# Will this change to a Trainium2 kernel pass its check?

The kernel runs 3 model parts in a row (opt, t5dec, granited) on the 8 cores of one Trainium2 chip. It is written with Tile and Bass and kept as a source tree under src/, which a build step joins into one file. The check builds it, runs it in the instruction-level simulator with the race detector on, and compares the outputs with a reference. The source before the change passes.

## The change

~~~diff
--- a/src/common/heads.py
+++ b/src/common/heads.py
@@ -1,48 +1,59 @@
 from src.common.matmul import turn_columns
 from src.common.names import BF16, P
 from src.common.softmax import softmax
-from src.common.weave import COLUMN, Pe, Wait
+from src.common.weave import COLUMN, Pe, Until, Wait
 HEAD = 64
+HEADS = 4
 SCALE = 0.125
+SOFTMAX = 1.8
 BANK = 512
-def score_views(kit, q, k, rows, pair, width, causal_at):
+def _scores(kit, place, q, k, rows, pair, width, causal_at):
     nc, views = kit.nc, []
     for at in range(0, width, BANK):
         n = min(BANK, width - at)
-        s = kit.arena.att([P, n])
+        s = getattr(kit.arena, place)([P, n])
         nc.tensor.matmul(s[:], lhsT=q[rows, pair, :], rhs=k[rows, pair, at : at + n], start=True, stop=causal_at is None)
         if causal_at is not None:
             nc.tensor.matmul(s[:, causal_at:n], lhsT=kit.const.ident[:], rhs=kit.const.causal[:], start=False, stop=True)
         views.append(s[:])
     return views
-def attend(kit, q, k, values, width, causal_at=None, bias=None):
-    nc = kit.nc
+def _head(kit, head, q, k, values, mix, width, causal_at, finished):
+    pair, hp = divmod(head, 2)
+    rows = slice(hp * HEAD, (hp + 1) * HEAD)
+    banks, blocks = -(-width // BANK), width // P
     small = "_small" if width <= 3 * P else ""
-    together = 2 if width <= BANK else 1
+    place = "acc" if banks > 1 and hp else "att"
+    yield from kit.claim("prob" + small)
+    yield from kit.claim(place, banks)
+    views = _scores(kit, place, q, k, rows, pair, width, causal_at)
+    prob = kit.tile([P, width], BF16, "prob" + small)
+    softmax(kit, views, SCALE, prob[:])
+    yield Pe((width + P) * COLUMN)
+    yield Wait(SOFTMAX + width / 450)
+    kit.release(place, banks)
+    turned = yield from turn_columns(kit, prob[:], blocks, "turn" + small)
+    yield Wait(0.3 + width / 1000)
+    for b in range(blocks):
+        ends = dict(start=b == 0, stop=b == blocks - 1)
+        at = head * HEAD
+        kit.nc.tensor.matmul(mix[rows, pair, :], lhsT=values(b)[:, at : at + HEAD], rhs=turned[:, b, :], **ends)
+    kit.release("prob" + small)
+    finished.append(head)
+    yield Pe(width * COLUMN)
+def attend(kit, rank, q, k, values, width, causal_at=None, bias=None):
+    yield from kit.claim("acc")
+    mix = kit.arena.acc([P, 2, P])
+    finished = []
+    for head in range(HEADS):
+        kit.weave.add(_head(kit, head, q, k, values, mix, width, causal_at, finished), rank + head / 10)
+    yield Until(lambda: len(finished) == HEADS)
     mixed = kit.tile([P, 2, P], BF16, "mixed")
     for pair in range(2):
-        yield from kit.claim("acc")
-        mix = kit.arena.acc([P, P])
-        for first in range(0, 2, together):
-            heads = range(first, first + together)
-            rows = [slice(hp * HEAD, (hp + 1) * HEAD) for hp in heads]
-            groups = [score_views(kit, q, k, r, pair, width, causal_at) for r in rows]
-            probs = [kit.tile([P, width], BF16, "prob" + small) for _ in heads]
-            softmax(kit, groups, SCALE, [p[:] for p in probs])
-            yield Pe(together * (width + P) * COLUMN)
-            yield Wait(2.2 + together * width / 500)
-            for hp, r, prob in zip(heads, rows, probs):
-                turned = yield from turn_columns(kit, prob[:], width // P, "turn" + small)
-                yield Wait(0.3 + width / 1000)
-                at = (2 * pair + hp) * HEAD
-                for b in range(width // P):
-                    ends = dict(start=b == 0, stop=b == width // P - 1)
-                    nc.tensor.matmul(mix[r, :], lhsT=values(b)[:, at : at + HEAD], rhs=turned[:, b, :], **ends)
-                yield Pe(width * COLUMN)
         if bias is None:
-            kit.copy(mixed[:, pair, :], mix[:])
+            kit.copy(mixed[:, pair, :], mix[:, pair, :])
         else:
-            nc.vector.tensor_scalar_add(mixed[:, pair, :], mix[:], bias[:, pair : pair + 1])
-        kit.release("acc")
+            kit.nc.vector.tensor_scalar_add(mixed[:, pair, :], mix[:, pair, :], bias[:, pair : pair + 1])
+    kit.release("acc")
+    yield Wait(0.8)
     return mixed
 
--- a/src/common/kit.py
+++ b/src/common/kit.py
@@ -1,15 +1,16 @@
-from src.common.arena import ACC, PLAN, Arena
+from src.common.arena import ACC, ATT, PLAN, Arena
 from src.common.consts import Consts
 from src.common.names import ACT
-from src.common.weave import Until
+from src.common.weave import Until, Weave
 class Kit:
     def __init__(self, tc, stack):
         self.tc, self.nc = tc, tc.nc
+        self.weave = Weave()
         self.nc.scalar.preload_act_table_set("natural_log_exp_and_others")
         self.arena = Arena(tc, stack)
         self.const = Consts(self.nc, self.arena.const)
         self.busy = {"act": 0.0, "dve": 0.0}
-        self.left = {"acc": ACC[1], "hid": PLAN["hid"][2]}
+        self.left = {"acc": ACC[1], "att": ATT[1]} | {tag: PLAN[tag][2] for tag in ("hid", "prob", "prob_small")}
     def tile(self, shape, dtype, tag):
         return self.arena.tile(shape, dtype, tag)
     def claim(self, tag, count=1):
--- a/src/common/softmax.py
+++ b/src/common/softmax.py
@@ -1,33 +1,27 @@
 from src.common.names import ACT, ALU, AX, F32
-def softmax(kit, groups, scale, probs):
+def softmax(kit, views, scale, prob):
     nc = kit.nc
-    rows = groups[0][0].shape[0]
+    rows, n = views[0].shape[0], len(views)
     column = lambda n=1: kit.tile([rows, n], F32, "col")
-    tops, sums, shifts = [], [], []
-    for views in groups:
-        top = column(len(views))
-        for i, view in enumerate(views):
-            nc.vector.reduce_max(top[:, i : i + 1], view, axis=AX.X)
-        if len(views) > 1:
-            joined = column()
-            nc.vector.reduce_max(joined[:], top[:], axis=AX.X)
-            top = joined
-        shift = column()
-        nc.vector.tensor_scalar(shift[:], top[:], -scale, None, ALU.mult)
-        shifts.append(shift)
-    for views, shift, prob in zip(groups, shifts, probs):
-        total, at = column(len(views)), 0
-        for i, view in enumerate(views):
-            width = view.shape[1]
-            nc.scalar.activation(prob[:, at : at + width], view, ACT.Exp, bias=shift[:, 0:1], scale=scale, accum_out=total[:, i : i + 1])
-            at += width
-        sums.append(total)
-    for views, total, prob in zip(groups, sums, probs):
-        if len(views) > 1:
-            joined = column()
-            nc.vector.reduce_sum(joined[:], total[:], axis=AX.X)
-            total = joined
-        inverse = column()
-        nc.vector.reciprocal(inverse[:], total[:])
-        nc.vector.tensor_scalar(prob, prob, inverse[:, 0:1], None, ALU.mult)
+    top = column(n)
+    for i, view in enumerate(views):
+        nc.vector.reduce_max(top[:, i : i + 1], view, axis=AX.X)
+    if n > 1:
+        joined = column()
+        nc.vector.reduce_max(joined[:], top[:], axis=AX.X)
+        top = joined
+    shift = column()
+    nc.vector.tensor_scalar(shift[:], top[:], -scale, None, ALU.mult)
+    total, at = column(n), 0
+    for i, view in enumerate(views):
+        width = view.shape[1]
+        nc.scalar.activation(prob[:, at : at + width], view, ACT.Exp, bias=shift[:, 0:1], scale=scale, accum_out=total[:, i : i + 1])
+        at += width
+    if n > 1:
+        joined = column()
+        nc.vector.reduce_sum(joined[:], total[:], axis=AX.X)
+        total = joined
+    inverse = column()
+    nc.vector.reciprocal(inverse[:], total[:])
+    nc.vector.tensor_scalar(prob, prob, inverse[:, 0:1], None, ALU.mult)
 
--- a/src/common/stream.py
+++ b/src/common/stream.py
@@ -1,18 +1,37 @@
 from src.common.arena import SLOT, SLOTS
 from src.common.names import BF16, P
-from src.common.weave import Until
+from src.common.weave import At, Until
+RUN = 512
+RATE, DELAY = 0.28, 2.5
 class Load:
     def __init__(self, key, shape, parts, uses=1):
         self.key, self.shape, self.parts, self.uses = key, shape, parts, uses
-        self.tile = None
+        self.tile, self.arrives = None, 0.0
 def whole(key, view, uses=1):
-    return Load(key, list(view.shape[1:]), [(lambda t: t, view)], uses)
+    a, rest = view.shape[1], list(view.shape[2:])
+    run = 1
+    for n in rest:
+        run *= n
+    cut = RUN // 2
+    names = " ".join(f"d{i}" for i in range(len(rest)))
+    parts = []
+    if run <= cut:
+        parts.append((lambda t: t, view))
+    elif len(rest) == 2 and rest[1] == cut:
+        for h in range(rest[0]):
+            parts.append((lambda t, h=h: t[:, :, h], view[:, :, h]))
+    else:
+        fold = lambda t, i: t[:, i].rearrange(f"p {names} -> p ({names})").rearrange("p (n c) -> p n c", c=cut)
+        for i in range(a):
+            parts.append((lambda t, i=i: fold(t, i), fold(view, i)))
+    return Load(key, [a, *rest], parts, uses)
 def empty(key, shape, uses=1):
     return Load(key, shape, [], uses)
 class Stream:
     def __init__(self, kit):
         self.kit = kit
         self.loads, self.by_key, self.started, self.free = [], {}, 0, SLOTS
+        self.queued = 0.0
     def add(self, loads):
         for one in loads:
             self.by_key[one.key] = one
@@ -33,11 +52,15 @@
         one.tile = slot[:, 0:size].rearrange(f"p ({' '.join(names)}) -> p {' '.join(names)}", **dict(zip(names, one.shape)))
         for select, view in one.parts:
             self.kit.nc.sync.dma_start(out=select(one.tile), in_=view)
+        if one.parts:
+            self.queued = max(self.queued, self.kit.weave.now) + 2 * P * size / RATE / 1e6
+            one.arrives = self.queued + DELAY
     def loaded(self, *key):
         return self.by_key[key].tile is not None
     def need(self, *keys):
         if not all(self.loaded(*key) for key in keys):
             yield Until(lambda: all(self.loaded(*key) for key in keys))
+        yield At(max(self.by_key[key].arrives for key in keys))
     def get(self, *key):
         one = self.by_key[key]
         assert one.tile is not None, f"{key} is not loaded: the ring is too small for the order of stages"
--- a/src/common/weave.py
+++ b/src/common/weave.py
@@ -4,6 +4,9 @@
     def __init__(self, us):
         self.us = us
 class Wait:
+    def __init__(self, us):
+        self.us = us
+class At:
     def __init__(self, us):
         self.us = us
 class Until:
@@ -42,6 +45,8 @@
                 self.now += said.us
             elif isinstance(said, Wait):
                 task.ready = self.now + said.us
+            elif isinstance(said, At):
+                task.ready = said.us
             else:
                 task.test = said.test
 
--- a/src/opt/attention.py
+++ b/src/opt/attention.py
@@ -34,8 +34,7 @@
 def attention(kit, state, stream, layer, chunk, every):
     q = yield from projections(kit, state, stream, layer, chunk, every)
     bias = state.cols[:, 2, layer, :]
-    mixed = yield from attend(kit, q, state.k, lambda b: state.v[:, b, :], (chunk + 1) * P, chunk * P, bias)
-    yield Wait(0.4)
+    mixed = yield from attend(kit, chunk, q, state.k, lambda b: state.v[:, b, :], (chunk + 1) * P, chunk * P, bias)
     w = stream.get("opt", layer, "o")
     part = yield from partial_rows(kit, lambda k: mixed[:, k, :], [w[:, 0, :], w[:, 1, :]])
     stream.done("opt", layer, "o")
--- a/src/schedule.py
+++ b/src/schedule.py
@@ -1,7 +1,7 @@
 from src.common.kit import Kit
 from src.common.names import ENGINE
 from src.common.stream import Stream
-from src.common.weave import Weave
+from src.common.weave import Wait
 from src.granited import plan as granite_plan
 from src.granited import stages as granite
 from src.granited.cache import turn_keys
@@ -14,10 +14,13 @@
 from src.t5dec import memory
 from src.t5dec import plan as t5_plan
 from src.t5dec import stages as t5
+def later(act, when):
+    yield Wait(when)
+    act()
 def run(tc, stack, ins, outs):
     kit = Kit(tc, stack)
     stream = Stream(kit)
-    stream.add(opt_plan.loads(ins) + t5_plan.memory_loads(ins) + t5_plan.loads(ins) + granite_plan.loads(ins))
+    stream.add(opt_plan.loads(ins) + t5_plan.loads(ins) + granite_plan.loads(ins))
     first = OptState(kit, ins)
     small = kit.nc.gpsimd
     stream.pump(3)
@@ -26,12 +29,11 @@
     third = GraniteState(kit, ins, small)
     stream.pump()
     given = {}
-    weave = Weave()
+    weave = kit.weave
     with tc.manual_schedule(engines={ENGINE.PE, ENGINE.Activation, ENGINE.DVE, ENGINE.SP}):
         first.begin()
-        first.finish()
-        second.finish()
-        third.finish()
+        for finish, when in ((first.finish, 8.0), (second.finish, 60.0), (third.finish, 100.0)):
+            weave.add(later(finish, when), -3)
         for c in range(CHUNKS):
             weave.add(opt.chunk(kit, first, stream, c, outs[0], given), c)
         weave.add(memory.prepare(kit, second.memory, stream, ins["t5dec_mem"], small), 10)
--- a/src/t5dec/attention.py
+++ b/src/t5dec/attention.py
@@ -6,7 +6,6 @@
 def _block(w):
     return lambda j: w[:, j % 8, j // 8, :]
 def _output(kit, stream, name, mixed):
-    yield Wait(0.4)
     w = stream.get("t5", name)
     part = yield from partial_rows(kit, lambda k: mixed[:, k, :], [w[:, 0, :], w[:, 1, :]])
     stream.done("t5", name)
@@ -29,7 +28,7 @@
     yield Wait(0.8)
     turned = yield from turn_columns(kit, rows[:], 4, "rows")
     yield Wait(0.8)
-    mixed = yield from attend(kit, turned[:, 0:2, :], turned[:, 2:4, :], lambda b: values[:], P, 0)
+    mixed = yield from attend(kit, -1, turned[:, 0:2, :], turned[:, 2:4, :], lambda b: values[:], P, 0)
     return (yield from _output(kit, stream, "o", mixed))
 def cross_attention(kit, stream, every, memory):
     yield from stream.need(("t5", "cq"), ("t5", "co"))
@@ -44,6 +43,6 @@
     yield Wait(0.7)
     turned = yield from turn_columns(kit, rows[:], 2, "q")
     yield Wait(0.6)
-    mixed = yield from attend(kit, turned[:], memory.keys[:], lambda b: memory.values[:, b, :], MEMORY)
+    mixed = yield from attend(kit, -1, turned[:], memory.keys[:], lambda b: memory.values[:, b, :], MEMORY)
     return (yield from _output(kit, stream, "co", mixed))
 
--- a/src/t5dec/plan.py
+++ b/src/t5dec/plan.py
@@ -1,13 +1,14 @@
 from src.common.layout import BLOCKS, plain_rows, weight_rows
 from src.common.stream import empty, whole
 from src.t5dec.config import DOWN_LOADS, GATE_LOADS, MEMORY, QUARTERS
-def memory_loads(ins):
+def _memory_loads(ins):
     out = [whole(("t5", n), weight_rows(ins[f"t5dec_w_{n}"]), QUARTERS) for n in ("ck", "cv")]
     return out + [empty(("t5", "memory", i), [MEMORY // QUARTERS, BLOCKS]) for i in range(QUARTERS)]
 def loads(ins):
     w = lambda name: ins[f"t5dec_w_{name}"]
     out = [whole(("t5", n), weight_rows(w(n))) for n in "qkv"]
     out.append(whole(("t5", "o"), plain_rows(w("o"))))
+    out += _memory_loads(ins)
     out.append(whole(("t5", "cq"), weight_rows(w("cq"))))
     out.append(whole(("t5", "co"), plain_rows(w("co"))))
     for i, (a, b) in enumerate(GATE_LOADS):
~~~

## Review

The change adds claims on att, prob and acc and moves heads into woven tasks. How does src/common/arena.py size and place acc, att, prob and the ring?

~~~text
$ cat -n src/common/arena.py | sed -n '1,80p'
1	from src.common.names import BF16, F32, P
2	KB = 1024
3	SLOT = 8 * KB
4	SLOTS = 13
5	PLAN = {}
6	_at = 0
7	def _place(**tags):
8	    global _at
9	    for tag, (size, bufs) in tags.items():
10	        PLAN[tag] = (_at, size, bufs)
11	        _at += size * bufs
12	def _share(tag, over, size, bufs, skip=0):
13	    PLAN[tag] = (PLAN[over][0] + skip, size, bufs)
14	_place(w=(SLOT, SLOTS))
15	_place(every=(4 * KB, 4), recv=(4 * KB, 2), part=(4 * KB, 2))
16	_place(x=(KB, 6), mid=(KB, 3), half=(512, 8), rows=(KB, 2), q=(512, 3), mixed=(512, 2))
17	_place(prob=(2 * KB, 2), turn=(2 * KB, 2), hid=(2 * KB, 2), hidT=(2 * KB, 2))
18	_share("prob_small", "prob", 768, 5)
19	_share("turn_small", "turn", 768, 5)
20	_place(col=(64, 24))
21	_place(opt_k=(1536, 1), opt_v=(1536, 1), mem_mine=(4 * KB, 1), mem_keys=(4 * KB, 1), mem_values=(4 * KB, 1))
22	_share("gate", "every", 2 * KB, 3, 8 * KB)
23	_share("row32", "recv", KB, 8)
24	_share("own32", "x", 512, 18)
25	_share("wide32", "part", 2 * KB, 3)
26	TOTAL = _at
27	BANK = 2 * KB
28	ACC, ATT, TURNS = (0, 4), (4, 2), (6, 2)
29	class Arena:
30	    def __init__(self, tc, stack):
31	        self.const = stack.enter_context(tc.sbuf_pool(name="const", bufs=1))
32	        self.bytes = stack.enter_context(tc.sbuf_pool(name="arena", bufs=1))
33	        self.banks = stack.enter_context(tc.psum_pool(name="banks", bufs=1))
34	    def tile(self, shape, dtype, tag):
35	        at, size, bufs = PLAN[tag]
36	        return self.bytes.tile(shape, dtype, name=tag, tag=tag, bufs=bufs, offset=at)
37	    def _bank(self, name, place, shape, dtype):
38	        first, count = place
39	        return self.banks.tile(shape, dtype, name=name, tag=name, bufs=count, offset=first * BANK)
40	    def acc(self, shape, dtype=F32):
41	        return self._bank("acc", ACC, shape, dtype)
42	    def att(self, shape, dtype=F32):
43	        return self._bank("att", ATT, shape, dtype)
44	    def turn(self, shape, dtype=BF16):
45	        return self._bank("turn", TURNS, shape, dtype)
~~~

The diff delays three finish calls and adds nested tasks. In what order does src/schedule.py issue begin, finish, the chunks and the decoders?

~~~text
$ cat -n src/schedule.py | sed -n '1,60p'
1	from src.common.kit import Kit
2	from src.common.names import ENGINE
3	from src.common.stream import Stream
4	from src.common.weave import Weave
5	from src.granited import plan as granite_plan
6	from src.granited import stages as granite
7	from src.granited.cache import turn_keys
8	from src.granited.config import LAYERS as GRANITE_LAYERS
9	from src.granited.state import GraniteState
10	from src.opt import plan as opt_plan
11	from src.opt import stages as opt
12	from src.opt.config import CHUNKS
13	from src.opt.state import OptState
14	from src.t5dec import memory
15	from src.t5dec import plan as t5_plan
16	from src.t5dec import stages as t5
17	def run(tc, stack, ins, outs):
18	    kit = Kit(tc, stack)
19	    stream = Stream(kit)
20	    stream.add(opt_plan.loads(ins) + t5_plan.memory_loads(ins) + t5_plan.loads(ins) + granite_plan.loads(ins))
21	    first = OptState(kit, ins)
22	    small = kit.nc.gpsimd
23	    stream.pump(3)
24	    first.load_rest(small)
25	    second = t5.T5State(kit, ins, small)
26	    third = GraniteState(kit, ins, small)
27	    stream.pump()
28	    given = {}
29	    weave = Weave()
30	    with tc.manual_schedule(engines={ENGINE.PE, ENGINE.Activation, ENGINE.DVE, ENGINE.SP}):
31	        first.begin()
32	        first.finish()
33	        second.finish()
34	        third.finish()
35	        for c in range(CHUNKS):
36	            weave.add(opt.chunk(kit, first, stream, c, outs[0], given), c)
37	        weave.add(memory.prepare(kit, second.memory, stream, ins["t5dec_mem"], small), 10)
38	        weave.add(t5.decoder(kit, second, stream, given, outs[1], given), -1)
39	        for i in range(GRANITE_LAYERS):
40	            weave.add(turn_keys(kit, stream, i, third), 20 + i)
41	        weave.add(granite.decode(kit, third, stream, given, outs[2]), -2)
42	        weave.run()
43	    print(f"weave: {weave.now:.0f} us, PE idle {weave.idle:.0f}")
~~~

arena.py places att, acc and turn as fixed bank groups and lets prob_small and turn_small lie over prob and turn. Each arena tile is asked for with a fixed offset and a bufs count. Which documents hold the rules for tile offset, bufs and manual_schedule?

~~~text
$ grep -rnE 'manual_schedule|offset=N|bufs=|tile_release|oldest' docs
(library or docs, not printed)
~~~

The next page to read is docs/trainium-docs/programming-models/02-tile.md, from line 48 for offsets and from line 184 for manual order. What waits does a tile's first write get?

~~~text
$ cat -n docs/trainium-docs/programming-models/02-tile.md | sed -n '26,100p'
(library or docs, not printed)
~~~

Line 48 of the page says that Tile makes the first write of a tile placed with offset= wait for the last use of the tiles that were written earlier on the same bytes. How does manual order interact with slot allocation, on lines 180 to 235 of the same page?

~~~text
$ cat -n docs/trainium-docs/programming-models/02-tile.md | sed -n '165,235p'
(library or docs, not printed)
~~~

Lines 184 to 206 say that the engines listed for manual_schedule keep the written order of their instructions within it, and that the compile stops with a deadlock when the pool slot needed by one instruction is freed by nothing but a later instruction of the same engine; line 224 says slots come from a free pool. Hence the open hazards: prob beside prob_small, turn beside turn_small, late finish calls. The schedule takes the T5 state and decoder from src/t5dec/stages.py. Which state does that decoder touch, and when?

~~~text
$ cat -n src/t5dec/stages.py | sed -n '1,50p'
1	from src.common import own
2	from src.common.consts import spread_vectors
3	from src.common.layout import BLOCKS, FEATS, OWN
4	from src.common.names import BF16, F32, P
5	from src.common.weave import Until
6	from src.t5dec import attention
7	from src.t5dec.config import EPS, VECTORS
8	from src.t5dec.memory import Memory
9	from src.t5dec.mlp import mlp
10	KEPT = 32
11	class T5State:
12	    def __init__(self, kit, ins, dma):
13	        views = [ins[f"t5dec_{v}"].unsqueeze(0) for v in VECTORS]
14	        vectors, self.finish = spread_vectors(kit, views, "t5_vectors", dma)
15	        self.gain = lambda name: vectors[:, VECTORS.index(name), :]
16	        self.memory = Memory(kit)
17	def decoder(kit, state, stream, before, out, after):
18	    yield Until(lambda: before.get(0) is not None)
19	    x = kit.tile([P, FEATS], F32, "x")
20	    kit.nc.vector.tensor_copy(x[:], before[0][:])
21	    sums = kit.tile([P, 2], F32, "col")
22	    h = yield from own.rms_norm(kit, x, sums, state.gain("g_a"), EPS, first=True)
23	    every = yield from own.share(kit, h, "t5")
24	    part = yield from attention.self_attention(kit, stream, every)
25	    x, sums = yield from own.collect(kit, part, x, "t5")
26	    h = yield from own.rms_norm(kit, x, sums, state.gain("g_c"), EPS)
27	    every = yield from own.share(kit, h, "t5")
28	    yield Until(lambda: state.memory.ready)
29	    part = yield from attention.cross_attention(kit, stream, every, state.memory)
30	    x, sums = yield from own.collect(kit, part, x, "t5")
31	    h = yield from own.rms_norm(kit, x, sums, state.gain("g_m"), EPS)
32	    every = yield from own.share(kit, h, "t5")
33	    part = yield from mlp(kit, stream, every)
34	    x, _ = yield from own.collect(kit, part, x, "t5")
35	    y = kit.tile([P, FEATS], BF16, "half")
36	    kit.nc.vector.tensor_copy(y[:], x[:])
37	    every = yield from own.share(kit, y, "t5")
38	    first = kit.tile([P, BLOCKS, KEPT], BF16, "row32")
39	    given = every[:, 0 : KEPT // OWN, :].rearrange("q r (t j) -> q j (r t)", j=BLOCKS)
40	    kit.nc.vector.tensor_copy(first[:], given)
41	    after["x"] = first
42	    yield from own.publish(kit, y, out, "t5")
~~~

OPT chunks are woven at ranks equal to their number. What does src/opt/stages.py make each chunk wait for?

~~~text
$ cat -n src/opt/stages.py | sed -n '1,60p'
1	from src.common import own
2	from src.common.layout import FEATS
3	from src.common.names import BF16, F32, P
4	from src.common.weave import Until
5	from src.opt.attention import attention
6	from src.opt.config import CHUNKS, EPS, LAYERS
7	from src.opt.mlp import mlp
8	def chunk(kit, state, stream, c, out, results):
9	    name = ("opt", c)
10	    vector = state.vector
11	    sums = kit.tile([P, 2], F32, "col")
12	    h = yield from own.layer_norm(kit, state.xs[c], sums, vector("g_a", 0), vector("b_a", 0), EPS, first=True)
13	    every = yield from own.share(kit, h, name)
14	    for layer in range(LAYERS):
15	        yield Until(lambda: state.keyed >= layer * CHUNKS + c)
16	        part = yield from attention(kit, state, stream, layer, c, every)
17	        x, sums = yield from own.collect(kit, part, state.xs[c], name, vector("b_o", layer))
18	        h = yield from own.layer_norm(kit, x, sums, vector("g_m", layer), vector("b_m", layer), EPS)
19	        every = yield from own.share(kit, h, name)
20	        part = yield from mlp(kit, state, stream, layer, every)
21	        x, sums = yield from own.collect(kit, part, x, name, vector("b_down", layer))
22	        state.xs[c] = x
23	        if layer + 1 < LAYERS:
24	            h = yield from own.layer_norm(kit, x, sums, vector("g_a", layer + 1), vector("b_a", layer + 1), EPS)
25	            every = yield from own.share(kit, h, name)
26	    y = kit.tile([P, FEATS], BF16, "half")
27	    kit.nc.vector.tensor_copy(y[:], x[:])
28	    results[c] = y
29	    yield from own.publish(kit, y, out[c * P : (c + 1) * P, :], name)
~~~

The diff defers OptState.finish to 8.0. What do begin, load_rest and finish in src/opt/state.py write?

~~~text
$ cat -n src/opt/state.py | sed -n '1,70p'
1	from concourse import bass
2	from src.common.consts import spread_vectors
3	from src.common.layout import FEATS, own_rows
4	from src.common.names import ALU, BF16, F32, P
5	from src.opt.config import CHUNKS, HIDDEN, LAYERS, VECTORS
6	class OptState:
7	    def __init__(self, kit, ins):
8	        self.kit, self.ins = kit, ins
9	        raw = kit.arena.const.tile([P, CHUNKS, FEATS], BF16, name="x_raw")
10	        mine = own_rows(ins["opt_x"], CHUNKS)[bass.ds(kit.nc.sync.partition_id(), 1)].squeeze(0)
11	        kit.nc.sync.dma_start(out=raw[:], in_=mine)
12	        self.raw, self.xs = raw, []
13	        views = [ins[f"opt_{v}"] for v in VECTORS]
14	        self.early, self.finish_early = spread_vectors(kit, views[:2], "opt_early", kit.nc.scalar)
15	        self.k = kit.tile([P, 2, CHUNKS * P], BF16, "opt_k")
16	        self.v = kit.tile([P, CHUNKS, 256], BF16, "opt_v")
17	        self.keyed = 0
18	    def load_rest(self, dma):
19	        kit, ins = self.kit, self.ins
20	        views = [ins[f"opt_{v}"] for v in VECTORS]
21	        self.late, self.finish_late = spread_vectors(kit, views[2:], "opt_late", dma)
22	        pool = kit.arena.const
23	        self.rows = pool.tile([3 * LAYERS * 2, P], BF16, name="opt_bias_rows")
24	        for i, name in enumerate("qkv"):
25	            at = slice(4 * i, 4 * i + 4)
26	            dma.dma_start(out=self.rows[at, :], in_=ins[f"opt_b_{name}"].rearrange("l (k p) -> (l k) p", p=P))
27	        self.up_bias = pool.tile([LAYERS, HIDDEN], BF16, name="opt_up_bias")
28	        dma.dma_start(out=self.up_bias[:], in_=ins["opt_b_up"])
29	    def begin(self):
30	        for c in range(CHUNKS):
31	            one = self.kit.tile([P, FEATS], F32, "x")
32	            self.kit.nc.vector.tensor_copy(one[:], self.raw[:, c, :])
33	            self.xs.append(one)
34	        self.finish_early()
35	    def finish(self):
36	        kit = self.kit
37	        self.finish_late()
38	        turn = kit.arena.turn([P, 3, LAYERS, 2])
39	        kit.transpose(turn[:].rearrange("p a b c -> p (a b c)"), self.rows[:])
40	        self.cols = kit.arena.const.tile([P, 3, LAYERS, 2], F32, name="opt_cols")
41	        kit.nc.vector.tensor_copy(self.cols[:], turn[:])
42	        self.pick = kit.arena.const.tile([LAYERS, LAYERS, P], BF16, name="opt_pick")
43	        spread = kit.const.ident32[0:LAYERS, 0:LAYERS].unsqueeze(2).to_broadcast([LAYERS, LAYERS, P])
44	        kit.nc.vector.tensor_copy(self.pick[:], spread)
45	    def vector(self, name, layer):
46	        i = VECTORS.index(name)
47	        return self.early[:, i * LAYERS + layer, :] if i < 2 else self.late[:, (i - 2) * LAYERS + layer, :]
~~~

Each chunk goes through layer_norm, share and collect of own. Which tiles do they take, and what Wait times do they add in src/common/own.py?

~~~text
$ cat -n src/common/own.py | sed -n '1,80p'
1	from src.common import exchange
2	from src.common.layout import FEATS, OWN, all_rows
3	from src.common.names import ACT, ALU, AX, BF16, CORES, F32, P
4	from src.common.weave import TURN, Pe, Wait
5	SCATTER, GATHER = 6.0, 5.5
6	SUMMED, SCALED, TURNED = 3.6, 2.0, 1.0
7	def collect(kit, part, x, stream, bias=None):
8	    nc = kit.nc
9	    if bias is not None:
10	        nc.gpsimd.tensor_tensor(x[:], x[:], bias, ALU.add)
11	    recv = kit.tile([P, CORES, FEATS], BF16, "recv")
12	    exchange.scatter(kit, recv[:], part[:], stream)
13	    yield Wait(SCATTER)
14	    total = kit.tile([P, FEATS], F32, "mid")
15	    nc.vector.reduce_sum(total[:], recv[:].rearrange("p r f -> p f r"), axis=AX.X)
16	    new = kit.tile([P, FEATS], F32, "x")
17	    sums = kit.tile([P, 2], F32, "col")
18	    nc.vector.scalar_tensor_tensor(new[:], total[:], 1.0, x[:], ALU.mult, ALU.add, accum_out=sums[:, 0:1])
19	    return new, sums
20	def inverse_root(kit, view, eps, tag="col"):
21	    log = kit.tile(list(view.shape), F32, tag)
22	    kit.nc.scalar.activation(log[:], view, ACT.Ln, bias=kit.const.column(eps))
23	    root = kit.tile(list(view.shape), F32, tag)
24	    kit.nc.scalar.activation(root[:], log[:], ACT.Exp, scale=-0.5)
25	    return root
26	def means(kit, x, sums, first):
27	    nc = kit.nc
28	    if first:
29	        nc.vector.reduce_sum(sums[:, 0:1], x[:], axis=AX.X)
30	    square = kit.tile([P, FEATS], BF16, "half")
31	    nc.scalar.activation(square[:], x[:], ACT.Square, accum_out=sums[:, 1:2])
32	    yield Wait(1.0 if first else SUMMED)
33	    stats = kit.arena.turn([P, 2], F32)
34	    lhs = kit.const.token_mean[:].rearrange("p t g -> p (t g)")
35	    nc.tensor.matmul(stats[:], lhsT=lhs, rhs=sums[:], start=True, stop=True)
36	    return stats
37	def layer_norm(kit, x, sums, gain, bias, eps, first=False):
38	    nc = kit.nc
39	    stats = yield from means(kit, x, sums, first)
40	    got = kit.tile([P, 2], F32, "col")
41	    nc.vector.tensor_copy(got[:], stats[:])
42	    spread = kit.tile([P, 1], F32, "col")
43	    nc.vector.scalar_tensor_tensor(spread[:], got[:, 0:1], got[:, 0:1], got[:, 1:2], ALU.mult, ALU.subtract, reverse1=True)
44	    rstd = inverse_root(kit, spread[:], eps)
45	    mid = kit.tile([P, FEATS], F32, "mid")
46	    nc.vector.scalar_tensor_tensor(mid[:], x[:], got[:, 0:1], gain, ALU.subtract, ALU.mult)
47	    h = kit.tile([P, FEATS], BF16, "half")
48	    nc.vector.scalar_tensor_tensor(h[:], mid[:], rstd[:, 0:1], bias, ALU.mult, ALU.add)
49	    yield Wait(SCALED)
50	    return h
51	def rms_norm(kit, x, sums, gain, eps, first=False):
52	    stats = yield from means(kit, x, sums, first)
53	    rstd = inverse_root(kit, stats[:, 1:2], eps)
54	    h = kit.tile([P, FEATS], BF16, "half")
55	    kit.nc.vector.scalar_tensor_tensor(h[:], x[:], rstd[:, 0:1], gain, ALU.mult, ALU.mult)
56	    yield Wait(SCALED)
57	    return h
58	def share(kit, h, stream):
59	    turn = kit.arena.turn([P, 2, P])
60	    for half in range(2):
61	        kit.transpose(turn[:, half, :], h[:, half:FEATS:2])
62	    mine = kit.tile([P, FEATS], BF16, "half")
63	    kit.copy(mine[:].rearrange("q (t h g) -> q h t g", t=OWN, h=2), turn[:].rearrange("q h (t g) -> q h t g", t=OWN))
64	    yield Pe(2 * TURN)
65	    every = kit.tile([P, CORES, FEATS], BF16, "every")
66	    exchange.gather(kit, every[:], mine[:], stream)
67	    yield Wait(GATHER + TURNED)
68	    return every
69	def publish(kit, y, out, stream):
70	    every = kit.tile([P, CORES, FEATS], BF16, "every")
71	    exchange.gather(kit, every[:], y[:], stream)
72	    yield Wait(GATHER)
73	    kit.nc.sync.dma_start(out=all_rows(out), in_=every[:])
~~~

The waits of collect and share are 6.0 and 5.5 plus 1.0. Another risk is fold in whole: are the views of src/common/layout.py contiguous enough to merge?

~~~text
$ cat -n src/common/layout.py | sed -n '1,50p'
1	from src.common.names import CORES, P
2	SEG = 8
3	FEATS = 256
4	OWN = P // CORES
5	BLOCKS = 16
6	def blocks():
7	    return [(h * SEG + g, h, g) for h in range(2) for g in range(SEG)]
8	def weight_rows(w):
9	    return w.rearrange("(g q h) n -> q g h n", g=SEG, h=2)
10	def plain_rows(w):
11	    return w.rearrange("(k p) n -> p k n", p=P)
12	def tokens_of(every, j):
13	    return every.rearrange("q r (t j) -> q (r t) j", j=BLOCKS)[:, :, j]
14	def out_block(w, h, g):
15	    return w[:, g * FEATS + h : (g + 1) * FEATS : 2]
16	def own_rows(x, chunks):
17	    return x.rearrange("(c r t) (g f) -> r (t g) c f", c=chunks, r=CORES, g=SEG)
18	def all_rows(y):
19	    return y.rearrange("(r t) (g f) -> (t g) r f", r=CORES, g=SEG)
~~~

The weight views keep h and n contiguous in memory, so (d0 d1) merges. The fold branch takes a view whose run exceeds 256, unless it has four axes, the last of 256. Which whole calls and shapes do the plan files of src hold, in opt, t5dec and granited, and how many VECTORS do the configs list?

~~~text
$ grep -rnE 'whole\(|_LOADS =|Load\(|HIDDEN =|COLS =|LAYERS =|VECTORS =' src
src/common/stream.py:8:def whole(key, view, uses=1):
src/common/stream.py:9:    return Load(key, list(view.shape[1:]), [(lambda t: t, view)], uses)
src/common/stream.py:11:    return Load(key, shape, [], uses)
src/t5dec/config.py:3:HIDDEN = 640
src/t5dec/config.py:4:COLS = 256
src/t5dec/config.py:12:VECTORS = ("g_a", "g_c", "g_m")
src/t5dec/config.py:13:GATE_LOADS = ((0, 3), (3, 6), (6, 8))
src/t5dec/config.py:14:DOWN_LOADS = ((0, 2), (2, 4), (4, 5))
src/t5dec/plan.py:5:    out = [whole(("t5", n), weight_rows(ins[f"t5dec_w_{n}"]), QUARTERS) for n in ("ck", "cv")]
src/t5dec/plan.py:9:    out = [whole(("t5", n), weight_rows(w(n))) for n in "qkv"]
src/t5dec/plan.py:10:    out.append(whole(("t5", "o"), plain_rows(w("o"))))
src/t5dec/plan.py:11:    out.append(whole(("t5", "cq"), weight_rows(w("cq"))))
src/t5dec/plan.py:12:    out.append(whole(("t5", "co"), plain_rows(w("co"))))
src/t5dec/plan.py:15:            out.append(whole(("t5", n, i), weight_rows(w(n))[:, a:b]))
src/t5dec/plan.py:17:        out.append(whole(("t5", "down", i), plain_rows(w("down"))[:, a:b]))
src/opt/config.py:2:LAYERS = 2
src/opt/config.py:5:HIDDEN = 1024
src/opt/config.py:6:COLS = 256
src/opt/config.py:19:VECTORS = ("g_a", "b_a", "b_o", "g_m", "b_m", "b_down")
src/opt/plan.py:10:            out.append(whole(key(name), weight_rows(w(name)), CHUNKS))
src/opt/plan.py:11:        out.append(whole(key("o"), plain_rows(w("o")), CHUNKS))
src/opt/plan.py:13:            out.append(whole(key("up", i), weight_rows(w("up"))[:, 2 * i : 2 * i + 2], CHUNKS))
src/opt/plan.py:15:            out.append(whole(key("down", i), plain_rows(w("down"))[:, 2 * i : 2 * i + 2], CHUNKS))
src/granited/config.py:2:LAYERS = 3
src/granited/config.py:8:HIDDEN = 512
src/granited/plan.py:11:        out.append(whole(key("past"), past("k")))
src/granited/plan.py:13:        out.append(whole(key("q"), weight_rows(w("q"))))
src/granited/plan.py:18:        out.append(Load(key("kv"), [8, 2, 2 * HEAD], parts))
src/granited/plan.py:19:        out.append(whole(key("values"), past("v")))
src/granited/plan.py:20:        out.append(whole(key("o"), plain_rows(w("o"))))
src/granited/plan.py:23:                out.append(whole(key(n, i), weight_rows(w(n))[:, 4 * i : 4 * i + 4]))
src/granited/plan.py:25:            out.append(whole(key("down", i), plain_rows(w("down"))[:, 2 * i : 2 * i + 2]))
~~~

Twice the HIDDEN values 640, 1024 and 512 gives 1280, 2048 and 1024, all multiples of 256. OptState.finish, through finish_late, and T5State.finish use the finish function of spread_vectors in src/common/consts.py. Which tile does it take for each raw vector, and is that tile held until finish?

~~~text
$ cat -n src/common/consts.py | sed -n '30,66p'
30	    def _causal(self):
31	        nc = self.nc
32	        self.causal = self.pool.tile([P, P], BF16, name="causal")
33	        nc.gpsimd.memset(self.causal[:], 0.0)
34	        nc.gpsimd.affine_select(self.causal[:], self.causal[:], [[-1, P]], ALU.is_ge, FAR, base=0, channel_multiplier=1)
35	def spread_vectors(kit, loads, name, dma):
36	    nc = kit.nc
37	    out = kit.arena.const.tile([P, sum(v.shape[0] for v in loads), FEATS], BF16, name=name)
38	    select = kit.const.group_rows[:].rearrange("g a b -> g (a b)")
39	    raws = []
40	    for v in loads:
41	        raw = kit.tile([SEG, v.shape[0], FEATS], BF16, "mid")
42	        dma.dma_start(out=raw[:], in_=v.rearrange("n (g f) -> g n f", g=SEG))
43	        raws.append(raw)
44	    def finish():
45	        at = 0
46	        for raw in raws:
47	            n = raw.shape[1]
48	            acc = kit.arena.acc([P, n, FEATS])
49	            nc.tensor.matmul(acc[:], lhsT=select, rhs=raw[:], start=True, stop=True)
50	            kit.copy(out[:, at : at + n, :], acc[:])
51	            at += n
52	    return out, finish
~~~

Lines 39 to 50 of src/common/consts.py answer that question: every raw vector is a mid tile, and its last reader is the PE matmul in finish. src/common/arena.py line 16 gives mid three slots. What does the check report for the changed kernel?

## Verdict

1. The change turns first.finish, second.finish and third.finish into woven tasks at 8, 60 and 100 us; before, schedule.py lines 32 to 34 issued them ahead of every chunk.
2. consts.py lines 39 to 50: each vector is loaded into a mid tile that lives until the PE matmul in finish. OptState has 2 early and 4 late vectors, T5State has 3; mid has 3 slots (arena.py line 16). begin frees the 2 early ones, and earlier-written loads likely take the free slots.
3. Each chunk's first layer_norm writes a mid tile (own.py line 46) after Wait 1.0; its result feeds the PE transposes of share (line 61) at about 3 us, before the finish matmuls at 8, and T5 vectors stay until 60.
4. PE is kept in written order, so transposes wait on mid, mid on finish, finish on the transposes: a cycle.
5. Closed: the fold views of the weights, since h and n are contiguous (layout.py lines 8 to 11).
6. Open, weighed lower: prob over prob_small, turn over turn_small, mixed, every and gate, and acc unclaimed in finish at 8 and 60 us. The mid cycle weighs most.

Forecast: deadlock.

## The check

~~~text
tile_stack_opt_t5dec_granited.py: 35 modules, 1395 lines
E   concourse.bass_interp.DeadlockException: Deadlock detected!
E   Tile mid_149 (needed by I-150, InstDMACopy from src/common/consts.py:42) is waiting for a slot of tag 'mid' (without tag= or offset=, a tile's tag is its name) of pool 'arena' (bufs=3); all of that tag's slots are held by mid_143, mid_145, mid_147.
E   Tile w_694 (needed by I-695, InstDMACopy from src/common/stream.py:54) is waiting for a slot of tag 'w' (without tag= or offset=, a tile's tag is its name) of pool 'arena' (bufs=13); all of that tag's slots are held by w_133, w_136, w_139, w_177, w_180, w_183, w_186, w_189, w_192, w_195, w_198, w_201, w_204.
E   If the tiles on a line above must be live at the same time, raise bufs= for their tag or give some of them another tag.
E   If tiles on the same bytes must be live at the same time, give one of them other bytes, for example with offset= or a larger ring window.
Core 0 deadlocked waiting for tile slot mid_149 (space=SB, bytes=131072, tag=Some("mid_arena_99")) in I-150
Core 0 deadlocked waiting for tile slot w_694 (space=SB, bytes=1048576, tag=Some("w_arena_99")) in I-695
(cores stuck: [0]; every core's waits and its program are in check.log)
1 failed
~~~

## Finding the cause

The build names mid_143, mid_145 and mid_147 as holders and mid_149, needed by the load at consts.py line 42, as waiting. Which instructions are printed in check.log as waiting?

~~~text
$ grep -rnE 'mid_|waiting|KB|kb|blocked|I-150|I-695' check.log
3:Core 0, ins I-159, InstDMACopy from src/common/consts.py:42 deadlocked waiting for instruction I-150, InstDMACopy from src/common/consts.py:42 to start in instruction I-159
4:Core 0, ins I-161, InstDMACopy from src/common/consts.py:42 deadlocked waiting for instruction I-159, InstDMACopy from src/common/consts.py:42 to start in instruction I-161
5:Core 0, ins I-163, InstDMACopy from src/common/consts.py:42 deadlocked waiting for instruction I-161, InstDMACopy from src/common/consts.py:42 to start in instruction I-163
6:Core 0, ins I-248, InstTensorScalarPtr from src/common/own.py:46 deadlocked waiting for instruction I-163, InstDMACopy from src/common/consts.py:42 to start in instruction I-248
7:Core 0, ins I-250, InstTensorScalarPtr from src/common/own.py:48 deadlocked waiting for instruction I-248, InstTensorScalarPtr from src/common/own.py:46 to complete in instruction I-250
8:Core 0, ins I-254, InstTensorCopy from src/common/own.py:41 deadlocked waiting for instruction I-250, InstTensorScalarPtr from src/common/own.py:48 to start in instruction I-254
9:Core 0, ins I-256, InstTensorScalarPtr from src/common/own.py:43 deadlocked waiting for instruction I-254, InstTensorCopy from src/common/own.py:41 to complete in instruction I-256
10:Core 0, ins I-258, InstActivation from src/common/own.py:22 deadlocked waiting for instruction I-256, InstTensorScalarPtr from src/common/own.py:43 to complete in instruction I-258
11:Core 0, ins I-260, InstActivation from src/common/own.py:24 deadlocked waiting for instruction I-258, InstActivation from src/common/own.py:22 to complete in instruction I-260
12:Core 0, ins I-262, InstTensorScalarPtr from src/common/own.py:46 deadlocked waiting for instruction I-254, InstTensorCopy from src/common/own.py:41 to complete in instruction I-262
13:Core 0, ins I-262, InstTensorScalarPtr from src/common/own.py:46 deadlocked waiting for instruction I-256, InstTensorScalarPtr from src/common/own.py:43 to start in instruction I-262
14:Core 0, ins I-262, InstTensorScalarPtr from src/common/own.py:46 deadlocked waiting for instruction I-248, InstTensorScalarPtr from src/common/own.py:46 to start in instruction I-262
15:Core 0, ins I-264, InstTensorScalarPtr from src/common/own.py:48 deadlocked waiting for instruction I-262, InstTensorScalarPtr from src/common/own.py:46 to complete in instruction I-264
16:Core 0, ins I-264, InstTensorScalarPtr from src/common/own.py:48 deadlocked waiting for instruction I-260, InstActivation from src/common/own.py:24 to complete in instruction I-264
17:Core 0, ins I-264, InstTensorScalarPtr from src/common/own.py:48 deadlocked waiting for instruction I-250, InstTensorScalarPtr from src/common/own.py:48 to start in instruction I-264
18:Core 0, ins I-268, InstTensorCopy from src/common/own.py:41 deadlocked waiting for instruction I-260, InstActivation from src/common/own.py:24 to start in instruction I-268
[cut]
~~~

A cure is likely to give the raw vectors other bytes than mid. Which spread_vectors calls and const tiles does src hold, with which vector counts, so that the number and size of the needed slots is known?

~~~text
$ grep -rnE 'spread_vectors|VECTORS|const\.tile|pool\.tile|\.finish|"mem_(keys|values|mine)"|BATCH =|\.copy_pred' src
src/schedule.py:35:        for finish, when in ((first.finish, 8.0), (second.finish, 60.0), (third.finish, 100.0)):
src/common/consts.py:8:        self.ident32 = pool.tile([P, P], F32, name="ident32")
src/common/consts.py:10:        self.ident = pool.tile([P, P], BF16, name="ident")
src/common/consts.py:17:            one = self.columns[value] = self.pool.tile([P, 1], F32, name=f"column{len(self.columns)}")
src/common/consts.py:22:        of_token = pool.tile([P, OWN], F32, name="of_token")
src/common/consts.py:24:        self.token_mean = pool.tile([P, OWN, SEG], F32, name="token_mean")
src/common/consts.py:27:        self.group_rows = pool.tile([SEG, OWN, SEG], BF16, name="group_rows")
src/common/consts.py:32:        self.causal = self.pool.tile([P, P], BF16, name="causal")
src/common/consts.py:35:def spread_vectors(kit, loads, name, dma):
src/common/consts.py:37:    out = kit.arena.const.tile([P, sum(v.shape[0] for v in loads), FEATS], BF16, name=name)
src/t5dec/stages.py:2:from src.common.consts import spread_vectors
src/t5dec/stages.py:7:from src.t5dec.config import EPS, VECTORS
src/t5dec/stages.py:13:        views = [ins[f"t5dec_{v}"].unsqueeze(0) for v in VECTORS]
src/t5dec/stages.py:14:        vectors, self.finish = spread_vectors(kit, views, "t5_vectors", dma)
src/t5dec/stages.py:15:        self.gain = lambda name: vectors[:, VECTORS.index(name), :]
src/t5dec/config.py:12:VECTORS = ("g_a", "g_c", "g_m")
src/t5dec/memory.py:12:        self.mine = kit.tile([P, P, BLOCKS], BF16, "mem_mine")
src/t5dec/memory.py:13:        self.keys = kit.tile([P, 2, MEMORY], BF16, "mem_keys")
src/t5dec/memory.py:14:        self.values = kit.tile([P, 2 * QUARTERS, COLS], BF16, "mem_values")
src/opt/config.py:19:VECTORS = ("g_a", "b_a", "b_o", "g_m", "b_m", "b_down")
src/opt/state.py:2:from src.common.consts import spread_vectors
src/opt/state.py:5:from src.opt.config import CHUNKS, HIDDEN, LAYERS, VECTORS
src/opt/state.py:9:        raw = kit.arena.const.tile([P, CHUNKS, FEATS], BF16, name="x_raw")
src/opt/state.py:13:        views = [ins[f"opt_{v}"] for v in VECTORS]
src/opt/state.py:14:        self.early, self.finish_early = spread_vectors(kit, views[:2], "opt_early", kit.nc.scalar)
src/opt/state.py:20:        views = [ins[f"opt_{v}"] for v in VECTORS]
src/opt/state.py:21:        self.late, self.finish_late = spread_vectors(kit, views[2:], "opt_late", dma)
src/opt/state.py:23:        self.rows = pool.tile([3 * LAYERS * 2, P], BF16, name="opt_bias_rows")
src/opt/state.py:27:        self.up_bias = pool.tile([LAYERS, HIDDEN], BF16, name="opt_up_bias")
src/opt/state.py:34:        self.finish_early()
src/opt/state.py:37:        self.finish_late()
src/opt/state.py:40:        self.cols = kit.arena.const.tile([P, 3, LAYERS, 2], F32, name="opt_cols")
src/opt/state.py:42:        self.pick = kit.arena.const.tile([LAYERS, LAYERS, P], BF16, name="opt_pick")
src/opt/state.py:46:        i = VECTORS.index(name)
src/granited/config.py:4:BATCH = 32
src/granited/state.py:11:        self.raw = self.pool.tile([SEG, 2, LAYERS, FEATS], BF16, name="granite_raw")
src/granited/state.py:14:        self.angle = self.pool.tile([1, 2, TURN], BF16, name="angle_row")
src/granited/state.py:18:        self.rank = self.pool.tile([P, CORES], F32, name="rank")
src/granited/state.py:26:        self.mean = self.pool.tile([P, P], BF16, name="row_mean")
src/granited/state.py:28:        self.ones = self.pool.tile([P, P], BF16, name="ones")
(48 lines in all)
~~~

The state of the third model part also loads small tensors. What does src/granited/state.py allocate before the woven region?

~~~text
$ grep -rnE . src/granited/state.py
1:import numpy as np
2:from concourse import bass
3:from src.common.layout import BLOCKS, FEATS, SEG
4:from src.common.names import ALU, AX, BF16, CORES, F32, P, WIDTH
5:from src.granited.config import BATCH, HEAD, HEADS, LAYERS
6:TURN = HEAD // 2
7:class GraniteState:
8:    def __init__(self, kit, ins, dma):
9:        self.kit, self.nc, self.pool = kit, kit.nc, kit.arena.const
10:        self.turned = 0
11:        self.raw = self.pool.tile([SEG, 2, LAYERS, FEATS], BF16, name="granite_raw")
12:        for i, name in enumerate(("g_a", "g_m")):
13:            dma.dma_start(out=self.raw[:, i], in_=ins[f"granited_{name}"].rearrange("l (g f) -> g l f", g=SEG))
14:        self.angle = self.pool.tile([1, 2, TURN], BF16, name="angle_row")
15:        for i, name in enumerate(("cos", "sin")):
16:            dma.dma_start(out=self.angle[:, i], in_=ins[f"granited_{name}"])
17:        eye = self.nc.inline_tensor(np.eye(CORES, dtype=np.float32), name="eye")
18:        self.rank = self.pool.tile([P, CORES], F32, name="rank")
19:        row = eye[:, :][bass.ds(dma.partition_id(), 1)]
20:        dma.dma_start(out=self.rank[:], in_=row.to_broadcast([P, CORES]))
21:    def finish(self):
22:        self._gains()
23:        self._rotations()
24:        self._sums()
25:        nc = self.nc
26:        self.mean = self.pool.tile([P, P], BF16, name="row_mean")
27:        nc.vector.memset(self.mean[:], 1.0 / WIDTH)
28:        self.ones = self.pool.tile([P, P], BF16, name="ones")
29:        nc.vector.memset(self.ones[:], 1.0)
30:        self.queries = self.pool.tile([P, BATCH, 2, HEADS], BF16, name="queries")
31:        nc.vector.memset(self.queries[:], 0.0)
32:        self.fresh = self.pool.tile([BATCH, 2, P], BF16, name="fresh_values")
33:        nc.vector.memset(self.fresh[:], 0.0)
34:    def _gains(self):
35:        self.gains = self.pool.tile([P, 2, LAYERS, BLOCKS], BF16, name="granite_gains")
36:        for i in range(2):
37:            turn = self.kit.arena.turn([P, LAYERS, 2, SEG])
38:            for layer in range(LAYERS):
39:                for half in range(2):
40:                    self.kit.transpose(turn[:, layer, half, :], self.raw[:, i, layer, half:FEATS:2])
(76 lines in all)
~~~

In check.log, lines 3 to 6 chain I-248, the mid write of own.py line 46, to I-163, the last load of consts.py line 42, and on to I-150. The granite vectors sit in the const pool and take no mid slot. Do the raw vectors build when they have slots of their own over mem_keys and mem_values?

The build stops because I-150, a vector load of src/common/consts.py line 42, waits for a mid slot while mid_143, mid_145 and mid_147 hold all three. Each is last read by the PE matmul of finish at line 49. check.log lines 3 to 6 chain I-248, the mid write of layer_norm (own.py line 46), behind I-163, a load queued on I-150. PE keeps written order, and the change to src/schedule.py writes the finish matmuls at 8 us and 60 us, after the PE transposes of share. So mid waits for finish, and finish for layer_norm. Before, finish was written ahead of every chunk. The four late OPT vectors and three T5 vectors now need slots that last until then.

~~~diff
--- a/src/common/arena.py
+++ b/src/common/arena.py
@@ -20,6 +20,7 @@
 _place(col=(64, 24))
 _place(opt_k=(1536, 1), opt_v=(1536, 1), mem_mine=(4 * KB, 1), mem_keys=(4 * KB, 1), mem_values=(4 * KB, 1))
 _share("gate", "every", 2 * KB, 3, 8 * KB)
+_share("raw", "mem_keys", KB, 8)
 _share("row32", "recv", KB, 8)
 _share("own32", "x", 512, 18)
 _share("wide32", "part", 2 * KB, 3)
--- a/src/common/consts.py
+++ b/src/common/consts.py
@@ -38,7 +38,7 @@
     select = kit.const.group_rows[:].rearrange("g a b -> g (a b)")
     raws = []
     for v in loads:
-        raw = kit.tile([SEG, v.shape[0], FEATS], BF16, "mid")
+        raw = kit.tile([SEG, v.shape[0], FEATS], BF16, "raw")
         dma.dma_start(out=raw[:], in_=v.rearrange("n (g f) -> g n f", g=SEG))
         raws.append(raw)
     def finish():
~~~

The mid cycle should go away: seven late vectors fit the eight raw slots once begin has freed the early two, and mem_keys and mem_values are likely first written after 60 us. The check likely passes; the largest remaining risk is a finish matmul that takes an unclaimed acc bank.

~~~text
tile_stack_opt_t5dec_granited.py: 35 modules, 1396 lines
Relative error of output 0 in the simulator: 5.104e-03
Relative error of output 1 in the simulator: 6.613e-03
Relative error of output 2 in the simulator: 7.539e-03
1 passed
~~~

The fix was run again with one part left out at a time (lines of the changed kernel):
- src/common/arena.py:23: needed; without it: E   KeyError: 'raw'
- src/common/consts.py:41: needed; without it: E   concourse.bass_interp.DeadlockException: Deadlock detected!

## Why

The changed src/schedule.py moves first.finish and second.finish from ahead of the chunks into tasks timed at 8 and 60 us. The raw vectors of src/common/consts.py line 41 are mid tiles, read by the PE matmul at line 49. At the build, mid_143, mid_145 and mid_147 held all three slots while load I-150 waited for one. check.log chains layer_norm's mid write I-248 behind vector loads that wait for I-150; on PE, kept in written order, share's transposes of its result precede the deferred matmuls. With tag raw and eight slots the check passed; without the tag change the deadlock returned. The runs do not separate the two finishes.

In these runs, raw vectors in mid's three slots passed with finish written before the chunks and deadlocked with it deferred; deferred finish passed with eight slots under their own tag.

Read before the verdict: src/common/arena.py:1-80, src/schedule.py:1-60, docs/trainium-docs/programming-models/02-tile.md:26-100, docs/trainium-docs/programming-models/02-tile.md:165-235, src/t5dec/stages.py:1-50, src/opt/stages.py:1-60, src/opt/state.py:1-70, src/common/own.py:1-80, src/common/layout.py:1-50, src/common/consts.py:30-66.
